# Will this change to a Trainium2 kernel pass its check?

The kernel runs 3 model parts in a row (internlm, longf, tinymoe) on the 8 cores of one Trainium2 chip. It is written with Tile and Bass and kept as a source tree under src/, which a build step joins into one file. The check builds it, runs it in the instruction-level simulator with the race detector on, and compares the outputs with a reference. The source before the change passes.

## The change

~~~diff
--- a/src/common/arena.py
+++ b/src/common/arena.py
@@ -18,7 +18,7 @@
     4: "q/k transposed of tiles 0..2, weights of a unit transposed; x1 transposed; norms; up, even",
     5: "scores, even units; internlm output, block 1; longf k of tile 0; longf up; gate, odd; added slices",
     6: "scores, odd units; longf q/v of tile 0; y0 turned back; longf down; up, odd",
-    7: "mix of a unit; gates of the expert layer; y0 of tile 0 turned back; longf down; rows of the expert layer (5 and 6 too); expert sum",
+    7: "mix of a unit; gates of the expert layer ahead of longf's units; y0 of tile 0 turned back; longf down; rows of the expert layer (5 and 6 too); expert sum",
 }
 class Places:
     def __init__(self, tensors):
--- a/src/longf/attend.py
+++ b/src/longf/attend.py
@@ -31,7 +31,8 @@
     return k.bank[7 - 4 * (u % 2)][0:64, 0:128]
 def mix_pe(k, u):
     t, h, n = where(u)
-    softmax.mix_pe(k, u, mix_bank(k, u), [k.t.vv[:, j, 64 * h : 64 * h + 64] for j in range(n // 128)], [(k.s.me, max(u - 1, FIRST_UNIT))])
+    free = [(k.s.gp, 3)] if u == FIRST_UNIT else [(k.s.me, max(u - 1, FIRST_UNIT))]
+    softmax.mix_pe(k, u, mix_bank(k, u), [k.t.vv[:, j, 64 * h : 64 * h + 64] for j in range(n // 128)], free)
 def mixed_dve(k, u):
     t, h, n = where(u)
     softmax.mixed(k, u, mix_bank(k, u), k.t.lmix[:, h, 128 * t : 128 * t + 128], k.nc.vector)
--- a/src/order/attention.py
+++ b/src/order/attention.py
@@ -3,15 +3,16 @@
 from src.longf import handover
 from src.longf import plan as lplan
 from src.longf import project as lproject
+from src.tinymoe import gates
 from src.tinymoe import plan as mplan
 def sp(k):
     plan.load(k)
     plan.load_output(k)
     lplan.load_heads(k)
+    mplan.load_small(k)
     plan.load_rest(k)
     mplan.load_pieces(k, 0, 1)
     lplan.load_small(k)
-    mplan.load_small(k)
     k.here = k.nc.sync.partition_id() == 0
 def pe(k):
     warm.ones_pe(k, 8, 6)
@@ -138,6 +139,7 @@
     attend.weigh_dve(k, 9)
     attend.mixed_dve(k, 8)
     attend.mixed_dve(k, 9)
+    gates.diagonal_dve(k)
     for b in range(3):
         output.block_dve(k, b)
 def pool(k):
--- a/src/order/longf.py
+++ b/src/order/longf.py
@@ -2,6 +2,7 @@
 from src.internlm import gather
 from src.internlm import output as first
 from src.longf import attend, handover, plan, project, scatter
+from src.tinymoe import gates
 from src.tinymoe import plan as mplan
 def sp(k):
     handover.out_sp(k)
@@ -12,6 +13,7 @@
 def pe(k):
     first.begin_pe(k, 1)
     first.early_pe(k)
+    gates.pe(k)
     for n in range(2):
         project.pe(k, n)
     warm.pe(k, 2, 7)
@@ -43,6 +45,7 @@
     for step, u in zip("xxtxttxxtxtt", (10, 11, 10, 12, 11, 12, 13, 14, 13, 15, 14, 15)):
         (attend.exp_act if step == "x" else attend.turned_act)(k, u)
 def dve(k):
+    gates.dve(k)
     for n in range(2):
         project.dve(k, n)
     steps = {"m": attend.max_dve, "w": attend.weigh_dve, "o": attend.mixed_dve}
--- a/src/order/mlp.py
+++ b/src/order/mlp.py
@@ -2,7 +2,7 @@
 from src.internlm import deliver
 from src.internlm import output as first
 from src.longf import finish, mlp, output, parts, plan, scatter
-from src.tinymoe import enter, gates
+from src.tinymoe import enter
 from src.tinymoe import plan as mplan
 def sp(k):
     scatter.out_sp(k)
@@ -20,7 +20,6 @@
     enter.sent_sp(k, (0, 1))
 def pe(k):
     first.late_pe(k)
-    gates.pe(k)
     output.begin_pe(k)
     first.begin_pe(k, 2)
     first.block_pe(k, 2, 7)
@@ -63,9 +62,7 @@
         enter.squares_act(k)
         enter.rms_act(k)
 def dve(k):
-    gates.diagonal_dve(k)
     first.dve(k, 1)
-    gates.dve(k)
     output.dve(k)
     mlp.turned_dve(k)
     first.dve(k, 2)
--- a/src/tinymoe/gates.py
+++ b/src/tinymoe/gates.py
@@ -1,11 +1,10 @@
 from src.common.types import ALU
-from src.longf.config import FIRST_UNIT, UNITS
+from src.internlm.config import UNITS
 from src.tinymoe.config import EXPERTS, TOKENS
 def diagonal_dve(k):
     dve, t, gp = k.nc.vector, k.t, k.s.gp
     k.stream.wait(dve, "gates")
     dve.wait_ge(k.s.idl, 16)
-    dve.wait_ge(k.s.xl, 1)
     dve.tensor_copy(t.gtf, t.gt).then_inc(gp, 1)
     dve.wait_ge(gp, 1)
     for e in range(EXPERTS):
@@ -14,7 +13,7 @@
 def pe(k):
     pe, t, s = k.nc.tensor, k.t, k.s
     pe.wait_ge(s.gp, 2)
-    pe.wait_ge(s.me, FIRST_UNIT + UNITS)
+    pe.wait_ge(s.me, UNITS)
     pe.matmul(k.bank[7][:, 0 : EXPERTS * TOKENS], t.ones[0:TOKENS, :], t.diag.rearrange("t e u -> t (e u)"), start=True, stop=True).then_inc(s.gq, 1)
 def dve(k):
     dve, t, s = k.nc.vector, k.t, k.s
--- a/src/tinymoe/plan.py
+++ b/src/tinymoe/plan.py
@@ -8,7 +8,7 @@
     "sg": (R2 + 19072, (128, 2, 4, 96), F32), "hid3": (R2 + 12928, (128, 2, 4, 96), BF),
     "got": (R4, (128, 8, 96), BF), "goth": (R4 + 1536, (64, 8, 96), BF), "gm": (R4 + 6400, (128, 12), BF), "gt": (R4 + 6432, (96, 5), BF),
     "gtf": (R4 + 6464, (96, 5), F32), "gb": (R4 + 6496, (128, 5, 96), F32), "xn": (R4 + 8416, (128, 384), BF), "hown": (R4 + 9184, (64, 12, 32), BF), "hx": (R1 + 14464, (64, 3, 12, 32), BF),
-    "tb": (R4 + 9952, (96, 192), BF), "onesf": (LAST, (64, 64), F32), "pickr": (LAST + 256, (64, 32), F32), "picked": (LAST + 384, (64, 12, 32), BF), "diag": (R2 + 3712, (96, 5, 96), BF),
+    "tb": (R4 + 9952, (96, 192), BF), "onesf": (LAST, (64, 64), F32), "pickr": (LAST + 256, (64, 32), F32), "picked": (LAST + 384, (64, 12, 32), BF), "diag": (R2 + 19072, (96, 5, 96), BF),
     **{f"piece{j}": (SLOTS[j % len(SLOTS)], (128, 4, 1536) if kind == "down" else (128, 12, 512), BF) for j, (kind, _) in enumerate(PIECES)},
 }
 LOCAL = "gp gq rq xs hp hw hr hs mg mu sl sb hd dw yy pd pa sm su".split()
~~~

## Review

The change moves the gates work earlier, shifts the tile diag to R2 + 19072, and reorders load_small. This look asks how src/tinymoe/gates.py orders its reads, writes and semaphores before the change, so that each hazard can be listed.

~~~text
$ cat -n src/tinymoe/gates.py | sed -n '1,60p'
1	from src.common.types import ALU
2	from src.longf.config import FIRST_UNIT, UNITS
3	from src.tinymoe.config import EXPERTS, TOKENS
4	def diagonal_dve(k):
5	    dve, t, gp = k.nc.vector, k.t, k.s.gp
6	    k.stream.wait(dve, "gates")
7	    dve.wait_ge(k.s.idl, 16)
8	    dve.wait_ge(k.s.xl, 1)
9	    dve.tensor_copy(t.gtf, t.gt).then_inc(gp, 1)
10	    dve.wait_ge(gp, 1)
11	    for e in range(EXPERTS):
12	        last = dve.tensor_scalar(t.diag[:, e], t.ident[0:TOKENS, 0:TOKENS], t.gtf[:, e : e + 1], None, ALU.mult)
13	    last.then_inc(gp, 1)
14	def pe(k):
15	    pe, t, s = k.nc.tensor, k.t, k.s
16	    pe.wait_ge(s.gp, 2)
17	    pe.wait_ge(s.me, FIRST_UNIT + UNITS)
18	    pe.matmul(k.bank[7][:, 0 : EXPERTS * TOKENS], t.ones[0:TOKENS, :], t.diag.rearrange("t e u -> t (e u)"), start=True, stop=True).then_inc(s.gq, 1)
19	def dve(k):
20	    dve, t, s = k.nc.vector, k.t, k.s
21	    dve.wait_ge(s.gq, 1)
22	    dve.tensor_copy(t.gb.rearrange("p e t -> p (e t)"), k.bank[7][:, 0 : EXPERTS * TOKENS]).then_inc(s.gp, 1)
~~~

gates.py lines 4 to 22 show that diagonal_dve waits xl of 1 on line 8 before it writes gtf and diag, and that pe waits on me before it writes bank 7. The change moves diag to R2 + 19072. This look asks where src/longf/plan.py places its tiles in R2.

~~~text
$ cat -n src/longf/plan.py | sed -n '1,70p'
1	from src.common.arena import C, R2
2	from src.common.stream import SHORT
3	from src.common.types import BF, F32
4	from src.longf.config import B_3, B_K, B_Q, B_V, HALF
5	PLACES = {
6	    "q": (R2, (128, 2, 256), BF), "kk": (R2 + 1024, (128, 2, 384), BF), "vv": (R2 + 2560, (128, 3, 192), BF),
7	    "lx": (R2 + 3712, (128, 2, 2, 3, 128), BF), "lown": (R2 + 8320, (128, 2, 3, 64), BF), "lmix": (R2 + 9088, (64, 3, 256), BF),
8	    "mixo": (R2 + 10624, (128, 6, 64), BF), "tmp": (R2 + 11392, (128, 384), F32), "x1": (R2 + 12928, (128, 384), F32),
9	    "x1b": (R2 + 14464, (128, 384), BF), "x1T": (R2 + 15232, (128, 3, 2, 64), BF), "xg": (R2 + 16000, (128, 4, 3, 2, 64), BF), "hid": (R2 + 19072, (128, 6, 256), BF),
10	    "part2": (R2 + 22144, (128, 2, 768), BF), "w3": (R2 + 22144, (128, 6, 128), BF), "got2": (R2 + 28288, (128, 4, 384), BF), "x1l": (R2 + 31360, (128, 384), BF),
11	    "y1b": (R2 + 34432, (128, 384), BF), "rows": (R2 + 35200, (128, 1536), BF), "vec": (R2 + 38272, (128, 4, 384), BF),
12	    "bn": (R2 + 41408, (128, 6), F32), "mv": (R2 + 41440, (128, 2), F32),
13	    "ln": (R2 + 41472, (128, 8), F32),
14	    "wq2": (C, (128, 6, 192), BF), "wk2": (C + 2304, (128, 6, 192), BF), "wv2": (C + 4608, (128, 6, 192), BF), "wo2": (C + 6912, (128, 6, 768), BF),
15	    "wu": (C + 16128, (128, 6, 768), BF), "wd": (C + 25344, (128, 6, 768), BF),
16	}
17	LOCAL = "lk lq ld la xl wj lo st pr rs ct xb xf xt xv up ge dn dc dd zz yb".split()
18	REMOTE = [*(f"x2r{l}{b}" for l in range(2) for b in range(3)), "x2h", *(f"x{n}{r}" for n in ("3r", "4b") for r in range(4)), "x4r", "y1r"]
19	SENT = ["x2s", "x2hs", "x3s", "x4s", "x4bs", "y1s"]
20	def load_heads(k):
21	    by_chunk = lambda n: k.ins["longf_" + n].rearrange("(h p c) n -> p h c n", h=2, c=3)
22	    heads = [(dst.rearrange("p (h c) n -> p h c n", h=2), by_chunk(n)) for dst, n in ((k.t.wq2, "w_q"), (k.t.wk2, "w_k"), (k.t.wv2, "w_v"))]
23	    k.stream.load("heads", *heads)
24	    parts = ((B_V, "b_v", 0, 192), (B_Q, "b_q", 0, 192), (B_K, "b_k", 0, 128), (B_3 + 64, "b_k", 128, 192))
25	    k.stream.load("biases", *((k.t.rows[64:65, at : at + hi - lo], k.ins["longf_" + n][lo:hi].unsqueeze(0)) for at, n, lo, hi in parts))
26	def load_small(k):
27	    t, ins = k.t, k.ins
28	    row = lambda n, lo, hi: ins["longf_" + n][lo:hi].unsqueeze(0)
29	    half = lambda n, h: row(n, HALF * h, HALF * h + HALF).to_broadcast([64, HALF])
30	    k.stream.load("bo", (t.rows[0:1, 768:1536], row("b_o", 0, 768)))
31	    k.stream.load("vec", *((t.vec[64 * h : 64 * h + 64, j], half(n, h)) for j, n in enumerate(("g_a", "b_a", "g_m", "b_m")) for h in range(2)))
32	    k.stream.load("bup", (t.rows[0:1, 0:768], row("b_up", 0, 768)))
33	    k.stream.load("bdown", (t.rows[32:33, 0:768], row("b_down", 0, 768)))
34	def load_rows(k, name, dst, source):
35	    src = k.ins["longf_" + source].rearrange("(c p) n -> p c n", p=128)
36	    k.stream.load(name, *((dst[:, c], src[:, c]) for c in range(6)), cut=SHORT)
37	def load_output(k):
38	    load_rows(k, "wo2", k.t.wo2, "w_o")
39	def load_up(k):
40	    load_rows(k, "wu", k.t.wu, "w_up")
41	def load_down(k):
42	    load_rows(k, "wd", k.t.wd, "w_down")
~~~

longf/plan.py has hid at the new offset of diag, and its line 9 ends xg where hid starts. The change moves diagonal_dve into the attention order. This look asks what comes before and after mixed_dve for unit 9 in src/order/attention.py.

~~~text
$ cat -n src/order/attention.py | sed -n '81,160p'
81	        if i == 2:
82	            norm.act(k, 4)
83	        attend.exp_act(k, u)
84	        attend.exp_act(k, u + 1)
85	        if i == 4:
86	            heads.act(k, 3)
87	        attend.turned_act(k, u)
88	        attend.turned_act(k, u + 1)
89	    attend.exp_act(k, 6)
90	    heads.act(k, 4)
91	    project.value_act(k, 4)
92	    attend.exp_act(k, 7)
93	    attend.turned_act(k, 6)
94	    attend.exp_act(k, 8)
95	    attend.turned_act(k, 7)
96	    attend.exp_act(k, 9)
97	    attend.turned_act(k, 8)
98	    attend.turned_act(k, 9)
99	def dve(k):
100	    for i in range(2):
101	        for b in range(2):
102	            turn.dve(k, i, b)
103	    project.products_dve(k, 0)
104	    turn.dve(k, 2, 0)
105	    turn.dve(k, 2, 1)
106	    for i in range(2, 5):
107	        u = 2 * (i - 2)
108	        project.products_dve(k, i - 1)
109	        if u:
110	            attend.mixed_dve(k, u - 1)
111	        attend.max_dve(k, u)
112	        attend.max_dve(k, u + 1)
113	        if i == 2:
114	            turn.dve(k, i + 1, 0)
115	        attend.weigh_dve(k, u)
116	        if i == 3:
117	            turn.dve(k, i + 1, 0)
118	        if i == 2:
119	            turn.dve(k, i + 1, 1)
120	        attend.weigh_dve(k, u + 1)
121	        if i == 3:
122	            turn.dve(k, i + 1, 1)
123	        if i < 4:
124	            attend.mixed_dve(k, u)
125	    project.products_dve(k, 4)
126	    project.sums(k, 4, 1, k.nc.vector)
127	    attend.mixed_dve(k, 4)
128	    attend.max_dve(k, 6)
129	    attend.max_dve(k, 7)
130	    attend.mixed_dve(k, 5)
131	    attend.weigh_dve(k, 6)
132	    attend.max_dve(k, 8)
133	    attend.weigh_dve(k, 7)
134	    attend.max_dve(k, 9)
135	    attend.mixed_dve(k, 6)
136	    attend.weigh_dve(k, 8)
137	    attend.mixed_dve(k, 7)
138	    attend.weigh_dve(k, 9)
139	    attend.mixed_dve(k, 8)
140	    attend.mixed_dve(k, 9)
141	    for b in range(3):
142	        output.block_dve(k, b)
143	def pool(k):
144	    consts.pool(k)
145	    for half in range(2):
146	        project.sums(k, 0, half, k.nc.gpsimd)
147	    for half in range(2):
148	        project.sums(k, 1, half, k.nc.gpsimd)
149	    for half in range(2):
150	        project.sums(k, 2, half, k.nc.gpsimd)
151	    gather.pool(k, 1)
152	    for half in range(2):
153	        project.sums(k, 3, half, k.nc.gpsimd)
154	    project.sums(k, 4, 0, k.nc.gpsimd)
155	    gather.pool(k, 2)
156	    lproject.join_pool(k)
157	    gather.pool(k, 3)
158	    gather.pool(k, 4)
159	    for b in range(3):
160	        handover.pool(k, b)
~~~

The change puts gates.pe after early_pe and gates.dve at the head of the vector list in src/order/longf.py. This look asks what every engine does in that phase and what touches bank 7 there.

~~~text
$ cat -n src/order/longf.py | sed -n '1,80p'
1	from src.common import warm
2	from src.internlm import gather
3	from src.internlm import output as first
4	from src.longf import attend, handover, plan, project, scatter
5	from src.tinymoe import plan as mplan
6	def sp(k):
7	    handover.out_sp(k)
8	    mplan.load_pieces(k, 1, 2)
9	    plan.load_output(k)
10	    mplan.load_pieces(k, 2, 3)
11	    plan.load_up(k)
12	def pe(k):
13	    first.begin_pe(k, 1)
14	    first.early_pe(k)
15	    for n in range(2):
16	        project.pe(k, n)
17	    warm.pe(k, 2, 7)
18	    for u in (10, 11, 12):
19	        attend.scores_pe(k, u)
20	    attend.turn_pe(k, 10)
21	    first.block_pe(k, 1, 5, 0, 6)
22	    attend.turn_pe(k, 11)
23	    attend.mix_pe(k, 10)
24	    first.block_pe(k, 1, 5, 6, 12)
25	    attend.turn_pe(k, 12)
26	    attend.mix_pe(k, 11)
27	    first.block_pe(k, 1, 5, 12, 16)
28	    attend.mix_pe(k, 12)
29	    for u in (13, 14, 15):
30	        attend.scores_pe(k, u)
31	    first.block_pe(k, 1, 6, 0, 4)
32	    attend.turn_pe(k, 13)
33	    first.block_pe(k, 1, 6, 4, 8)
34	    attend.turn_pe(k, 14)
35	    attend.mix_pe(k, 13)
36	    first.block_pe(k, 1, 6, 8, 12)
37	    attend.turn_pe(k, 15)
38	    attend.mix_pe(k, 14)
39	    attend.mix_pe(k, 15)
40	def act(k):
41	    for n in range(2):
42	        project.act(k, n)
43	    for step, u in zip("xxtxttxxtxtt", (10, 11, 10, 12, 11, 12, 13, 14, 13, 15, 14, 15)):
44	        (attend.exp_act if step == "x" else attend.turned_act)(k, u)
45	def dve(k):
46	    for n in range(2):
47	        project.dve(k, n)
48	    steps = {"m": attend.max_dve, "w": attend.weigh_dve, "o": attend.mixed_dve}
49	    for step, u in zip("mmwmwowoommwmwowoo", (10, 11, 10, 12, 11, 10, 12, 11, 12, 13, 14, 13, 15, 14, 13, 15, 14, 15)):
50	        steps[step](k, u)
51	def pool(k):
52	    handover.sent_pool(k)
53	    handover.halo_pool(k)
54	    gather.first_pool(k)
55	    scatter.pool(k)
56	PROGRAMS = (sp, pool, pe, act, dve)
~~~

gates.py increments gp three times, and the changed mix_pe waits for gp of 3 when u is FIRST_UNIT. This look asks which lines of src/ name gp, gq, idl, xl or me, so that each waiter and incrementer is known.

~~~text
$ grep -rnE 's\.(gp|gq|idl|xl|me)\b' src
src/tinymoe/gates.py:5:    dve, t, gp = k.nc.vector, k.t, k.s.gp
src/tinymoe/gates.py:7:    dve.wait_ge(k.s.idl, 16)
src/tinymoe/gates.py:8:    dve.wait_ge(k.s.xl, 1)
src/tinymoe/gates.py:16:    pe.wait_ge(s.gp, 2)
src/tinymoe/gates.py:17:    pe.wait_ge(s.me, FIRST_UNIT + UNITS)
src/tinymoe/gates.py:18:    pe.matmul(k.bank[7][:, 0 : EXPERTS * TOKENS], t.ones[0:TOKENS, :], t.diag.rearrange("t e u -> t (e u)"), start=True, stop=True).then_inc(s.gq, 1)
src/tinymoe/gates.py:21:    dve.wait_ge(s.gq, 1)
src/tinymoe/gates.py:22:    dve.tensor_copy(t.gb.rearrange("p e t -> p (e t)"), k.bank[7][:, 0 : EXPERTS * TOKENS]).then_inc(s.gp, 1)
src/internlm/turn.py:6:        pe.wait_ge(k.s.idl, 16)
src/internlm/attend.py:32:    softmax.mix_pe(k, u, k.bank[7][:, 0:128], [k.t.v[:, j] for j in range(i + 1)], [(k.s.ve, i + 1), (k.s.me, u)])
src/internlm/deliver.py:8:    pe.wait_ge(s.gp, 3)
src/internlm/gather.py:7:        g.wait_ge(s.me, GROUP * (i + 1))
src/internlm/gather.py:14:        g.wait_ge(s.me, GROUP)
src/common/consts.py:16:    k.nc.scalar.dma_start(k.t.ident, k.nc.inline_tensor(np.eye(128, dtype=ml_dtypes.bfloat16), name="identity")[:]).then_inc(k.s.idl, 16)
src/common/softmax.py:51:    copy(dst, mix).then_inc(k.s.me, 1)
src/longf/handover.py:24:        g.tensor_copy(t.lown, t.lx[:, l, :, :, lo : lo + 64]).then_inc(s.xl, 1)
src/longf/output.py:12:    pe.wait_ge(s.xl, 1)
src/longf/mlp.py:30:        pe.wait_ge(s.me, FIRST_UNIT + UNITS)
src/longf/attend.py:34:    softmax.mix_pe(k, u, mix_bank(k, u), [k.t.vv[:, j, 64 * h : 64 * h + 64] for j in range(n // 128)], [(k.s.me, max(u - 1, FIRST_UNIT))])
src/longf/scatter.py:7:        g.wait_ge(s.me, FIRST_UNIT + UNITS)
src/longf/scatter.py:14:    k.nc.sync.wait_ge(k.s.me, FIRST_UNIT + UNITS)
~~~

The grep prints deliver.py line 8 as a further waiter on gp of 3. The hazards now are: the bank 7 copy in gates.dve against warm.pe(k, 2, 7); deliver.py line 8, whose gp of 3 no longer follows me of 16; diag against hid. What does warm.pe write in which bank?

~~~text
$ cat -n src/common/warm.py | sed -n '1,40p'
1	def ones_pe(k, count, bank):
2	    k.nc.tensor.wait_ge(k.s.con, 1)
3	    rows = k.t.ones.unsqueeze(1).to_broadcast([128, 4, 128])
4	    for _ in range(count):
5	        k.nc.tensor.matmul(k.bank[bank], k.t.ones, rows, start=True, stop=True)
6	def pe(k, count, bank):
7	    rows = k.t.ident.unsqueeze(1).to_broadcast([128, 4, 128])
8	    for _ in range(count):
9	        k.nc.tensor.matmul(k.bank[bank], k.t.ident, rows, start=True, stop=True)
~~~

src/order/longf.py runs project.pe for 0 and 1, then warm.pe(k, 2, 7). This look asks whether project.pe waits on the vector engine after gates.dve, before that warm call, and which banks it uses.

~~~text
$ cat -n src/longf/project.py | sed -n '1,75p'
1	from src.common.matmul import accumulate
2	from src.common.types import ACT, ALU
3	from src.longf.config import B_3, B_K, B_Q, B_V, CHUNKS, SCALE, X_IN
4	ORDER = (1, 0)
5	KBANK, QBANK = (2, 5), (3, 6)
6	def join_pool(k):
7	    g, t = k.nc.gpsimd, k.t
8	    k.stream.wait(g, "heads")
9	    for n, w in enumerate((t.wq2, t.wk2)):
10	        g.tensor_copy(t.w3[:, :, 64 * n : 64 * n + 64], w[:, :, 128:192]).then_inc(k.s.wj, 1)
11	def pe(k, n):
12	    pe, t, s, l = k.nc.tensor, k.t, k.s, ORDER[n]
13	    if n == 0:
14	        k.stream.wait(pe, "heads", "biases")
15	        pe.wait_ge(s.ex, 10)
16	        pe.wait_ge(s.yb0, 3)
17	        pe.wait_ge(s.wj, 2)
18	    ones, row = t.ones[64:65, :], lambda at, lo, hi: t.rows[64:65, at + lo : at + hi]
19	    kacc, qacc = k.bank[KBANK[n]], k.bank[QBANK[n]]
20	    biases = [(kacc[:, 0:128], row(B_K, 0, 128), ones), (kacc[:, 128:256], row(B_3, 0, 128), ones), (qacc[:, 0:128], row(B_Q, 0, 128), ones), (qacc[:, 128:320], ones, row(B_V, 0, 192))]
21	    for j, (out, left, right) in enumerate(biases):
22	        pe.matmul(out, left, right, start=j % 2 == 0, stop=False, skip_group_check=True)
23	    x = [t.lx[:, l, c // 3, c % 3] for c in range(CHUNKS)]
24	    order = [c + h for c in range(3) for h in (0, 3)]
25	    for n, c in enumerate(order):
26	        if n % 2 == 0:
27	            pe.wait_ge(getattr(s, f"x2r{l}{c}"), X_IN)
28	        ends = n == CHUNKS - 1
29	        pe.matmul(kacc[:, 0:128], t.wk2[:, c, 0:128], x[c], start=False, stop=ends, skip_group_check=True)
30	        last = pe.matmul(kacc[:, 128:256], t.w3[:, c], x[c], start=False, stop=ends, skip_group_check=True)
31	    last.then_inc(s.lk, 1)
32	    accumulate(pe, qacc[:, 0:128], ((t.wq2[:, c, 0:128], x[c]) for c in order), new=False)
33	    accumulate(pe, qacc[:, 128:320], ((x[c], t.wv2[:, c]) for c in order), new=False).then_inc(s.lq, 1)
34	def dve(k, n):
35	    dve, t, l, acc = k.nc.vector, k.t, ORDER[n], k.bank[KBANK[n]]
36	    here = slice(128 * l, 128 * l + 128)
37	    dve.wait_ge(k.s.lk, n + 1)
38	    dve.tensor_copy(t.kk[:, 0, here], acc[:, 0:128])
39	    dve.tensor_copy(t.kk[0:64, 1, here], acc[64:128, 128:256])
40	    dve.tensor_scalar(t.q[0:64, 1, here], acc[0:64, 128:256], SCALE, None, ALU.mult).then_inc(k.s.ld, 1)
41	def act(k, n):
42	    a, t, l, acc = k.nc.scalar, k.t, ORDER[n], k.bank[QBANK[n]]
43	    a.wait_ge(k.s.lq, n + 1)
44	    a.activation(t.q[:, 0, 128 * l : 128 * l + 128], acc[:, 0:128], ACT.Copy, scale=SCALE)
45	    a.copy(t.vv[:, l], acc[:, 128:320]).then_inc(k.s.la, 1)
~~~

project.py lines 11 to 33 wait ex, yb0, wj and x2r, so a wait on gates.dve before warm.pe(k, 2, 7) is not seen there. deliver.py line 8 waits gp of 3, which in the old order came after me of 16 on the tensor engine and in the changed order comes before. This look asks which bank deliver.pe writes and what else it waits for.

~~~text
$ cat -n src/internlm/deliver.py | sed -n '1,45p'
1	from src.common.exchange import send
2	from src.common.routes import CORES, EIGHT, IDS, rank, to_any
3	from src.internlm.config import BLOCKS, FIRST, MIX1_OUT, columns_of, tile_of
4	from src.internlm.gather import sent_first
5	def pe(k):
6	    pe, t, s = k.nc.tensor, k.t, k.s
7	    pe.wait_ge(s.ys, 2)
8	    pe.wait_ge(s.gp, 3)
9	    for src, bank, n in ((t.yT, 6, 128), (t.yT0, 7, FIRST)):
10	        for b in range(BLOCKS):
11	            last = pe.transpose(k.bank16[bank][0:n, 128 * b : 128 * b + 128], src[:, b], t.ident)
12	        last.then_inc(s.nt, 1)
13	def act(k):
14	    a, t, s = k.nc.scalar, k.t, k.s
15	    a.wait_ge(s.x1s, MIX1_OUT)
16	    sent_first(k, a)
17	    for n, (dst, bank, rows) in enumerate(((t.yn, 6, 128), (t.yn0, 7, FIRST))):
18	        a.wait_ge(s.nt, n + 1)
19	        src = k.bank16[bank][0:rows]
20	        a.copy(dst[:, 0:384].rearrange("t (q b) -> t b q", b=3), src[:, 0:384].rearrange("t (b q) -> t b q", b=3))
21	        a.copy(dst[:, 384:1024], src[:, 384:1024]).then_inc(s.nv, 1)
22	def pool(k, ranks):
23	    g, t, s = k.nc.gpsimd, k.t, k.s
24	    for arm in g.switch_core_id(n=IDS):
25	        me = rank(arm)
26	        if me not in ranks:
27	            continue
28	        g.wait_ge(s.nv, 2)
29	        first = FIRST * (tile_of(me) - 1)
30	        for lo, at, n in columns_of(me):
31	            send(g, to_any(arm, 0), t.y0[128 * tile_of(me) : 128 * tile_of(me) + 128, lo : lo + n], t.yn[:, at : at + n], s.y0r, s.y0s)
32	            send(g, to_any(arm, 0), t.y0[first : first + FIRST, lo : lo + n], t.yn0[:, at : at + n], s.y0r, s.y0s)
33	def arrived_sp(k):
34	    sp, s = k.nc.sync, k.s
35	    sp.wait_ge(s.y0s, EIGHT * 4)
36	    for arm in sp.switch_core_id(n=IDS):
37	        if rank(arm) == 0:
38	            sp.wait_ge(s.y0r, EIGHT * CORES * 4)
39	    sp.clobber_nop([sp.lower_ap(k.t.y0)])
40	    sp.nop().then_inc(s.y0d, 1)
41	def rest_sp(k):
42	    for arm in k.nc.sync.switch_core_id(n=IDS):
43	        if rank(arm) == 0:
44	            k.nc.sync.wait_ge(k.s.pa, 2)
~~~

src/order/mlp.py runs late_pe, begin_pe and block_pe around the removed gates.pe. This look asks which banks src/internlm/output.py uses and what its tensor and vector steps wait for.

~~~text
$ cat -n src/internlm/output.py | sed -n '1,80p'
1	from src.common.matmul import accumulate
2	from src.common.routes import IDS, rank
3	from src.internlm.config import BLOCKS, CHUNKS, FIRST, MIX0_IN, MIX1_IN, STEPS, UNITS, block
4	LAST = (6, 7)
5	def blocks(k, n):
6	    lo, hi, bank = STEPS[n]
7	    return k.bank[bank][:, 0 : 128 * (hi - lo)].rearrange("p (b t) -> p b t", t=128)
8	def one(k, n, b):
9	    return blocks(k, n)[:, b - STEPS[n][0]] if n else k.bank[STEPS[0][2][b]][:, 0:128]
10	def first_blocks(k):
11	    return k.bank[STEPS[2][2]][:, 128 : 128 + FIRST * BLOCKS].rearrange("p (b t) -> p b t", t=FIRST)
12	def begin_pe(k, n):
13	    pe, t, s, (lo, hi, _) = k.nc.tensor, k.t, k.s, STEPS[n]
14	    if n == 0:
15	        k.stream.wait(pe, "xo", "wo_first")
16	        pe.wait_ge(s.ex, UNITS)
17	    elif n == 1:
18	        k.stream.wait(pe, "wo_rest")
19	        pe.wait_ge(s.te, UNITS)
20	    else:
21	        pe.wait_ge(s.ys, 1)
22	    for b in range(lo, hi):
23	        pe.matmul(one(k, n, b), block(t.xo, b), t.ident, start=n == 0 or b == lo, stop=False, skip_group_check=True)
24	    if n == 0:
25	        pe.wait_ge(s.x1r1, MIX1_IN)
26	def block_pe(k, n, b, first=0, end=CHUNKS):
27	    t = k.t
28	    pairs = ((block(t.wo[:, c], b), t.mixT[:, c // 2, c % 2]) for c in range(first, end))
29	    last = accumulate(k.nc.tensor, one(k, n, b), pairs, new=False, done=end == CHUNKS)
30	    if n == 0:
31	        last.then_inc(k.s.ob, 1)
32	    return last
33	def early_pe(k):
34	    for arm in k.nc.tensor.switch_core_id(n=IDS):
35	        for b in (3, 4) if rank(arm) not in LAST else ():
36	            block_pe(k, 1, b)
37	def late_pe(k):
38	    for arm in k.nc.tensor.switch_core_id(n=IDS):
39	        for b, lo in ((6, 12), (3, 0), (4, 0)) if rank(arm) in LAST else ((6, 12),):
40	            last = block_pe(k, 1, b, lo)
41	        last.then_inc(k.s.oo, 1)
42	def first_pe(k, lo, hi):
43	    pe, t, y = k.nc.tensor, k.t, first_blocks(k)
44	    if lo == 0:
45	        pe.wait_ge(k.s.x1r0, MIX0_IN)
46	    for b in range(lo, hi):
47	        x, ident = block(t.xo0, b), t.ident[0:FIRST, 0:FIRST]
48	        pe.matmul(y[:, b], x, ident, start=False, stop=False, skip_group_check=True)
49	        last = accumulate(pe, y[:, b], ((block(t.wo[:, c], b), t.mixT0[:, c // 2, c % 2]) for c in range(CHUNKS)), new=False)
50	    if hi == BLOCKS:
51	        last.then_inc(k.s.oo, 1)
52	def block_dve(k, b):
53	    dve, s = k.nc.vector, k.s
54	    dve.wait_ge(s.ob, b + 1)
55	    dve.tensor_copy(k.t.yT[:, b], one(k, 0, b)).then_inc(s.yb0, 1)
56	def dve(k, n):
57	    dve, t, (lo, hi, _) = k.nc.vector, k.t, STEPS[n]
58	    dve.wait_ge(k.s.oo, n)
59	    last = dve.tensor_copy(t.yT[:, lo:hi], blocks(k, n))
60	    if n == 2:
61	        last = dve.tensor_copy(t.yT0, first_blocks(k))
62	    last.then_inc(k.s.ys, 1)
~~~

longf/mlp.py line 30 waits me of 16. This look asks what its steps wait for and whether hid is ordered there.

~~~text
$ cat -n src/longf/mlp.py | sed -n '1,70p'
1	from src.common.exchange import send_all
2	from src.common.matmul import accumulate
3	from src.common.routes import IDS, order, rank
4	from src.common.types import ACT
5	from src.longf.config import CHUNKS, FIRST_UNIT, HALF, HIDDEN, MATES, UNITS, X1_IN
6	ROWS = (2, 3, 5)
7	def turn_pe(k):
8	    pe, s = k.nc.tensor, k.s
9	    pe.wait_ge(s.te, FIRST_UNIT + UNITS)
10	    pe.wait_ge(s.xb, 1)
11	    for c in range(3):
12	        last = pe.transpose(k.bank16[4][:, 128 * c : 128 * c + 128], k.t.x1b[:, 128 * c : 128 * c + 128], k.t.ident)
13	    last.then_inc(s.xt, 1)
14	def turned_dve(k):
15	    k.nc.vector.wait_ge(k.s.xt, 1)
16	    k.nc.vector.tensor_copy(k.t.x1T.rearrange("p c h t -> p (c h t)"), k.bank16[4][:, 0:HALF]).then_inc(k.s.xv, 1)
17	def share_pool(k):
18	    g, t, s = k.nc.gpsimd, k.t, k.s
19	    for arm in g.switch_core_id(n=IDS):
20	        g.wait_ge(s.xv, 1)
21	        me = rank(arm)
22	        own = (t.xg[:, me % MATES].rearrange("p c h t -> p (c h t)"), t.x1T.rearrange("p c h t -> p (c h t)"), 0)
23	        send_all(g, arm, {peer: [own] for peer in order(me)[::2]}, s.x4r, s.x4s)
24	def out_sp(k):
25	    k.nc.sync.wait_ge(k.s.xv, 1)
26	def up_pe(k, q):
27	    pe, t, s, acc = k.nc.tensor, k.t, k.s, k.bank[ROWS[q]]
28	    if q == 0:
29	        k.stream.wait(pe, "bup", "wu")
30	        pe.wait_ge(s.me, FIRST_UNIT + UNITS)
31	    for f in range(2):
32	        lo = 128 * (2 * q + f)
33	        ones = t.ones[0:1, :].unsqueeze(1).to_broadcast([1, 2, 128])
34	        pe.matmul(acc[:, 256 * f : 256 * f + 256], t.rows[0:1, lo : lo + 128], ones, start=f == 0, stop=False, skip_group_check=True)
35	    if q == 0:
36	        pe.wait_ge(s.x4r, X1_IN)
37	    for f in range(2):
38	        lo = 128 * (2 * q + f)
39	        pairs = ((t.wu[:, c, lo : lo + 128], t.xg[:, :, c % 3, c // 3]) for c in range(CHUNKS))
40	        last = accumulate(pe, acc[:, 256 * f : 256 * f + 256], pairs, new=False)
41	    last.then_inc(s.up, 1)
42	def gelu_act(k, q):
43	    k.nc.scalar.wait_ge(k.s.up, q + 1)
44	    k.nc.scalar.activation(k.t.hid[:, 2 * q : 2 * q + 2].rearrange("p f t -> p (f t)"), k.bank[ROWS[q]], ACT.Gelu_apprx_tanh).then_inc(k.s.ge, 1)
45	def output_of(k, tile):
46	    return k.every[:, 6 * tile : 6 * tile + 2].rearrange("p b n -> p (b n)")[:, 0:768]
47	def down_pe(k, tile, q):
48	    pe, t, s, y = k.nc.tensor, k.t, k.s, output_of(k, tile)
49	    parts = ((0, 512), (512, 768))
50	    if q == 0:
51	        if tile == 0:
52	            pe.wait_ge(s.xf, 1)
53	            pe.wait_ge(s.ys, 2)
54	            k.stream.wait(pe, "bdown", "wd")
55	        else:
56	            pe.wait_ge(s.nv, 2)
57	        for lo, hi in parts:
58	            pe.matmul(y[:, lo:hi], t.quarter[32:33, :], t.rows[32:33, lo:hi], start=True, stop=False, skip_group_check=True)
59	    pe.wait_ge(s.ge, q + 1)
60	    for f in (2 * q, 2 * q + 1):
61	        for lo, hi in parts:
62	            last = pe.matmul(y[:, lo:hi], t.hid[:, f, 128 * tile : 128 * tile + 128], t.wd[:, f, lo:hi], start=False, stop=f == HIDDEN - 1, skip_group_check=True)
63	    if q == 2:
64	        last.then_inc(s.dn, 1)
~~~

project.py line 27 waits x2r; its arrivals could order the warm call after gates.dve if the senders depend on gates.dve. This look asks what src/longf/handover.py waits for before it sends x2r.

~~~text
$ cat -n src/longf/handover.py | sed -n '1,60p'
1	from src.common.exchange import send_all
2	from src.common.routes import IDS, order, rank
3	from src.internlm.config import tile_of
4	from src.longf.config import HALO, LOCAL_TILE, LOCAL_TOKEN, X_IN, X_OUT
5	def pool(k, b):
6	    g, t, s = k.nc.gpsimd, k.t, k.s
7	    for arm in g.switch_core_id(n=IDS):
8	        g.wait_ge(s.yb0, b + 1)
9	        me = rank(arm)
10	        l = LOCAL_TILE[me // 4][tile_of(me)]
11	        send_all(g, arm, {peer: [(t.lx[:, l, me % 2, b], t.yT[:, b], 0)] for peer in order(me)[::2]}, getattr(s, f"x2r{l}{b}"), s.x2s)
12	def halo_pool(k):
13	    g, t, s = k.nc.gpsimd, k.t, k.s
14	    for arm in g.switch_core_id(n=IDS):
15	        g.wait_ge(s.ld, 1)
16	        g.wait_ge(s.la, 1)
17	        me = rank(arm)
18	        inner = [(t.kk[:, 0, 256:384], t.kk[:, 0, 128:256], 0), (t.kk[0:64, 1, 256:384], t.kk[0:64, 1, 128:256], 0), (t.vv[:, 2], t.vv[:, 1], 0)]
19	        send_all(g, arm, {me ^ 4: inner}, s.x2h, s.x2hs)
20	        for l in range(2):
21	            for b in range(3):
22	                g.wait_ge(getattr(s, f"x2r{l}{b}"), X_IN)
23	        l, lo = divmod(LOCAL_TOKEN[me], 128)
24	        g.tensor_copy(t.lown, t.lx[:, l, :, :, lo : lo + 64]).then_inc(s.xl, 1)
25	def out_sp(k):
26	    for arm in k.nc.sync.switch_core_id(n=IDS):
27	        if rank(arm) < 4:
28	            k.nc.sync.wait_ge(k.s.yb0, 3)
29	        else:
30	            k.nc.sync.wait_ge(k.s.ld, 1)
31	            k.nc.sync.wait_ge(k.s.la, 1)
32	def halo_out_sp(k):
33	    k.nc.sync.wait_ge(k.s.x2hs, HALO)
34	def sent_pool(k):
35	    k.nc.gpsimd.wait_ge(k.s.x2s, X_OUT)
~~~

handover.py lines 8 to 11 send x2r after yb0, an attention count, so x2r does not rest on gates.dve. This look asks which docs lines describe a race detector.

~~~text
$ grep -rnE '\b[Rr]ace (detector|detection|checker)|\bdata race|happens-before|detect_race' docs
(library or docs, not printed)
~~~

02-psum.md line 206 says that two engines' unordered accesses to one PSUM bank and quadrant are reported. For the bank 7 copy, no wait read between gates.pe and warm.pe(k, 2, 7) names gp or any count after gates.dve. deliver.pe is covered by ys of 2. Does the simulator report the copy against the warm matmuls?

## Verdict

1. The change runs gates.pe before project.pe and gates.dve at the head of longf's vector list; diag moves to R2 + 19072.
2. diag against hid: xg ends at 16000 + 4*3*2*64*2 = 19072. The hid write (longf/mlp.py 43-44) waits up, which the tensor engine raises after gates.pe. Closed.
3. No blocking cycle was found: gates.pe needs gp of 2 and me of 10, both raised in the attention vector list.
4. deliver.py line 8: gp of 3 no longer implies me of 16, but line 7 waits ys of 2, raised by first.dve after longf's vector list. up_pe waits me of 16 itself. Closed.
5. mix_pe(10) waits gp of 3, so it follows the bank 7 copy. gp is raised by three vector instructions in order. Closed.
6. Heaviest: src/order/longf.py line 17, warm.pe(k, 2, 7), writes all of bank 7 (warm.py 6-9) without a wait. It was safe after yb0 of 3 (project.py 16), which followed mixed_dve(9). Now gates.dve reads bank 7 after that count. project.pe waits streams, ex, yb0, wj and x2r; x2r is sent after yb0 (handover.py 8-11). None follows gates.dve; gp of 3 is awaited only later, in mix_pe(10). The copy and the warm matmuls are unordered: a data race.

Forecast: data race.

## The check

~~~text
tile_stack_internlm_longf_tinymoe.py: 44 modules, 1685 lines
E   concourse.bass_interp.WorkerRaceCondition: Worker process crashed during simulation: 4 (exit code 1)
E   Worker 4 raised bass_rust.PsumBankConflict: PSUM bank conflict (core 3): PE WRITE(banks) and the earlier DVE READ(banks) both use PSUM bank 7, partitions 0-31, and nothing orders them: the earlier instruction is DVE instruction #81 and engine PE is only synchronized with DVE instructions through #80. Two engines may not access one 2048-byte PSUM bank within the same 32-partition quadrant at the same time, reads included and whether or not their bytes overlap (here partitions 0-127 on DVE and 0-127 on PE): the bank is one single-ported RAM per partition and the hardware does not arbitrate. On trn2 the NEFF runs to completion and NRT reports TRAINIUM_NC_ERROR_TYPE_PSUM_COLLISION (NRT_EXEC_COMPLETED_WITH_ERR, code 1004), a colliding read can return corrupted data and a colliding Activation or DVE write is mostly dropped; measured for every pairing of a PE write, an Activation read or write and a DVE read or write in one block, clean across quadrants and across banks. Order the two with a semaphore wait, or put them on different banks. (neuron-cc's scheduler fences such pairs, in a p
E   Prior Instruction I-15214 : DVE TensorCopy wait:S[go1]>=1 out=[dt.float32@timed_kernel/gb_175_set:[[480, 128], [1, 480]]] in=[dt.float32@banks_set+3584:[[4096, 128], [1, 480]]]  update:S[gp]++1 layer=timed_kernel
E   Current Instruction I-15064 :  PE Matmult out=[dt.float32@banks_set+3584:[[4096, 128], [1, 512]]] in=[dt.bfloat16@timed_kernel/ident_94_set:[[128, 128], [0, 4], [1, 128]], dt.bfloat16@timed_kernel/ident_94_set:[[128, 128], [1, 128]]] start_tensor_calc=True stop_tensor_calc=True tile_size=(128, 128) tile_position=(0, 0)  layer=timed_kernel
E   Prior READ AP: PhysicalAccessPattern(ap=[[4096, 128], [1, 480]], offset=3584, dtype=dt.float32, dynamic_ap_info=None, memref='banks', memsetref='banks_set', shape_register=None, bass_ap=None)
E   Current WRITE AP: PhysicalAccessPattern(ap=[[4096, 128], [1, 512]], offset=3584, dtype=dt.float32, dynamic_ap_info=None, memref='banks', memsetref='banks_set', shape_register=None, bass_ap=None)
E   Prior Instruction Traceback:
E     File "test_sim_stack_internlm_longf_tinymoe.py", line 1161, in test_tile_stack_internlm_longf_tinymoe
E       _rtest()
E     File "test_sim_stack_internlm_longf_tinymoe.py", line 867, in test_tile_stack_internlm_longf_tinymoe
E       _ret = tile_stack_internlm_longf_tinymoe_kernel(tc, ins, outs)
E     File "src/main.py:45, in tile_stack_internlm_longf_tinymoe_kernel
E       section(k, name, programs, begun and getattr(k.s, begun), {n: getattr(k.s, sem) for n, sem in outputs.items()})
E     File "src/main.py:25, in section
E       program(k)
E     File "src/order/longf.py:48, in order_longf__dve
E       tinymoe_gates__dve(k)
E     File "src/tinymoe/gates.py:21, in tinymoe_gates__dve
E       dve.tensor_copy(t.gb.rearrange("p e t -> p (e t)"), k.bank[7][:, 0 : tinymoe_config__EXPERTS * tinymoe_config__TOKENS]).then_inc(s.gp, 1)
E   Current Instruction Traceback:
E     File "test_sim_stack_internlm_longf_tinymoe.py", line 1161, in test_tile_stack_internlm_longf_tinymoe
E       _rtest()
E     File "test_sim_stack_internlm_longf_tinymoe.py", line 867, in test_tile_stack_internlm_longf_tinymoe
E       _ret = tile_stack_internlm_longf_tinymoe_kernel(tc, ins, outs)
E     File "src/main.py:45, in tile_stack_internlm_longf_tinymoe_kernel
E       section(k, name, programs, begun and getattr(k.s, begun), {n: getattr(k.s, sem) for n, sem in outputs.items()})
E     File "src/main.py:25, in section
E       program(k)
E     File "src/order/longf.py:19, in order_longf__pe
E       common_warm__pe(k, 2, 7)
E     File "src/common/warm.py:9, in common_warm__pe
E       k.nc.tensor.matmul(k.bank[bank], k.t.ident, rows, start=True, stop=True)
1 failed
~~~

## Finding the cause

The run reported the warm matmuls at src/order/longf.py line 19 against the gates.dve copy on bank 7, with the tensor engine ordered one vector instruction short. The cure is a wait or another bank, and the removed me of 16 should stay harmless. This look asks which lines name warm.pe, STEPS and layernorm's bank.

~~~text
$ grep -rnE 'warm\.(ones_)?pe\(|STEPS =|common import .*layernorm|^ROWS|def pair_pe|k\.bank(16)?\[' src
src/tinymoe/gates.py:17:    pe.matmul(k.bank[7][:, 0 : EXPERTS * TOKENS], t.ones[0:TOKENS, :], t.diag.rearrange("t e u -> t (e u)"), start=True, stop=True).then_inc(s.gq, 1)
src/tinymoe/gates.py:21:    dve.tensor_copy(t.gb.rearrange("p e t -> p (e t)"), k.bank[7][:, 0 : EXPERTS * TOKENS]).then_inc(s.gp, 1)
src/tinymoe/down.py:4:    return k.bank[BANK[g]][:, 0 : 3 * TOKENS]
src/tinymoe/experts.py:5:    return k.bank[BANK[kind][e % 2]][:, 0 : BLOCKS * TOKENS]
src/tinymoe/reduce.py:21:    pe, t, y = k.nc.tensor, k.t, k.bank[5][0:TOKENS, 0:SLICE]
src/tinymoe/reduce.py:31:    k.nc.vector.tensor_copy(k.t.tb, k.bank[5][0:TOKENS, 0:SLICE]).then_inc(k.s.su, 1)
src/tinymoe/reduce.py:32:    k.nc.vector.tensor_copy(k.t.y2[:, 0:SLICE], k.bank[5][0:TOKENS, 0:SLICE]).then_inc(k.s.su, 1)
src/tinymoe/config.py:9:ROWS_IN, ROWS_OUT = 2, 8 * 2
src/tinymoe/enter.py:13:        warm.pe(k, 0 if rank(arm) < SOURCES else count, bank)
src/tinymoe/enter.py:17:def pair_pe(k):
src/tinymoe/enter.py:20:    k.nc.tensor.matmul(k.bank[4][:, 388:389], k.t.pair, k.t.ln[:, 4:5], start=True, stop=True).then_inc(k.s.rq, 1)
src/tinymoe/enter.py:24:    root.act(k, rq, 2, k.bank[4][:, 388:389], t.ln[:, 5:6], t.ln[:, 6:7], 1.0 / HALF, t.eps6)
src/tinymoe/enter.py:32:            out = k.bank[7][32 * h : 32 * h + 32, ROWS * c : ROWS * c + ROWS]
src/tinymoe/enter.py:39:    return k.bank[4][0:64, 392 : 392 + ROWS]
src/tinymoe/enter.py:46:    k.nc.vector.tensor_copy(k.t.picked.rearrange("p c t -> p (c t)"), k.bank[7][0:64, 0 : ROWS * CHUNKS]).then_inc(k.s.hw, 1)
src/tinymoe/enter.py:69:        pe.matmul(k.bank[5 + r][:, 0 : ROWS * CHUNKS], t.rep[0:64, :], t.hx[:, r], start=True, stop=True).then_inc(s.hr, 1)
src/tinymoe/enter.py:75:        rows = k.bank[5 + r][:, 0 : ROWS * CHUNKS].rearrange("p (c t) -> p c t", c=CHUNKS)
src/internlm/turn.py:13:            last = pe.transpose(k.bank16[b][:, 128 * c : 128 * c + 128], chunks[:, 8 * b + c], t.ident)
src/internlm/turn.py:23:    dve.tensor_tensor(t.hT[:, i % 2, 8 * b : 8 * b + 8], k.bank16[b].rearrange("p (c t) -> p c t", c=8), gain, ALU.mult).then_inc(k.s.xe, 1)
src/internlm/config.py:10:STEPS = ((0, 3, (0, 5, 2)), (3, 7, 1), (7, 8, 1))
src/internlm/output.py:7:    return k.bank[bank][:, 0 : 128 * (hi - lo)].rearrange("p (b t) -> p b t", t=128)
src/internlm/output.py:9:    return blocks(k, n)[:, b - STEPS[n][0]] if n else k.bank[STEPS[0][2][b]][:, 0:128]
src/internlm/output.py:11:    return k.bank[STEPS[2][2]][:, 128 : 128 + FIRST * BLOCKS].rearrange("p (b t) -> p b t", t=FIRST)
src/internlm/project.py:6:    pe, t, acc = k.nc.tensor, k.t, k.bank[2 + i % 2]
src/internlm/project.py:28:    heads = k.bank[2 + i % 2][:, 0:384].rearrange("t (h e) -> t h e", h=3)
src/internlm/project.py:44:    a.activation(t.v[:, i], k.bank[2 + i % 2][:, 384:512], ACT.Copy, scale=t.rms[:, i : i + 1]).then_inc(k.s.ve, 1)
src/internlm/attend.py:6:        return i, g, 128 * (i + 1), k.bank[5 + g], k.bank16[4]
src/internlm/attend.py:8:    return i, g, 640, two.rearrange("p b n -> p (b n)"), k.bank16[1 if g else 4]
src/internlm/attend.py:32:    softmax.mix_pe(k, u, k.bank[7][:, 0:128], [k.t.v[:, j] for j in range(i + 1)], [(k.s.ve, i + 1), (k.s.me, u)])
src/internlm/attend.py:35:    mix, mine = k.bank[7][:, 0:128], k.t.mine[:, i]
src/internlm/deliver.py:11:            last = pe.transpose(k.bank16[bank][0:n, 128 * b : 128 * b + 128], src[:, b], t.ident)
src/internlm/deliver.py:19:        src = k.bank16[bank][0:rows]
src/internlm/heads.py:4:    return k.bank16[4 if i < 3 else 1][:, 0:384].rearrange("e (h t) -> e h t", h=3)
src/common/warm.py:5:        k.nc.tensor.matmul(k.bank[bank], k.t.ones, rows, start=True, stop=True)
src/common/warm.py:9:        k.nc.tensor.matmul(k.bank[bank], k.t.ident, rows, start=True, stop=True)
src/common/layernorm.py:8:def pair_pe(k, r):
src/common/layernorm.py:12:    return k.bank[4][:, 384:386]
src/order/experts.py:10:    warm.pe(k, 2, 2)
src/order/experts.py:17:    warm.pe(k, 7, 3)
src/order/longf.py:19:    warm.pe(k, 2, 7)
(72 lines in all)
~~~

layernorm's own steps also run on the tensor engine where gates.pe was removed. This look asks what src/common/layernorm.py waits for before it writes PSUM.

~~~text
$ cat -n src/common/layernorm.py | sed -n '1,60p'
1	from src.common import root
2	from src.common.types import ALU
3	def stats_dve(k, r, src):
4	    dve, t, st = k.nc.vector, k.t, k.s.st
5	    dve.bn_stats(t.bn, src).then_inc(st, 1)
6	    dve.wait_ge(st, 4 * r + 1)
7	    dve.bn_aggr(t.mv, t.bn).then_inc(st, 1)
8	def pair_pe(k, r):
9	    k.nc.tensor.wait_ge(k.s.st, 4 * r + 2)
10	    k.nc.tensor.matmul(paired(k), k.t.pair, k.t.mv, start=True, stop=True).then_inc(k.s.pr, 1)
11	def paired(k):
12	    return k.bank[4][:, 384:386]
13	def spread_dve(k, r):
14	    dve, t, st = k.nc.vector, k.t, k.s.st
15	    dve.wait_ge(k.s.pr, r + 1)
16	    dve.tensor_tensor(t.ln[:, 0:1], t.mv[:, 0:1], paired(k)[:, 0:1], ALU.subtract).then_inc(st, 1)
17	    dve.wait_ge(st, 4 * r + 3)
18	    dve.scalar_tensor_tensor(t.ln[:, 1:2], t.ln[:, 0:1], t.ln[:, 0:1], paired(k)[:, 1:2], ALU.mult, ALU.add).then_inc(st, 1)
19	def deviation_act(k, r):
20	    t, rs = k.t, k.s.rs
21	    k.nc.scalar.wait_ge(k.s.st, 4 * r + 4)
22	    root.act(k, rs, 2 * r, t.ln[:, 1:2], t.ln[:, 2:3], t.ln[:, 3:4], 1.0, t.eps5)
23	def centre_dve(k, src, gain):
24	    k.nc.vector.scalar_tensor_tensor(k.t.tmp, src, paired(k)[:, 0:1], gain, ALU.subtract, ALU.mult).then_inc(k.s.ct, 1)
25	def scale_dve(k, r, count, dst, bias):
26	    k.nc.vector.wait_ge(k.s.ct, count)
27	    k.nc.vector.wait_ge(k.s.rs, 2 * r + 2)
28	    return k.nc.vector.scalar_tensor_tensor(dst, k.t.tmp, k.t.ln[:, 3:4], bias, ALU.mult, ALU.add)
~~~

The patch is to stand beside line 19 of the changed src/order/longf.py. This look asks how the tensor and vector lists of that file read now.

~~~text
$ cat -n src/order/longf.py | sed -n '1,60p'
1	from src.common import warm
2	from src.internlm import gather
3	from src.internlm import output as first
4	from src.longf import attend, handover, plan, project, scatter
5	from src.tinymoe import gates
6	from src.tinymoe import plan as mplan
7	def sp(k):
8	    handover.out_sp(k)
9	    mplan.load_pieces(k, 1, 2)
10	    plan.load_output(k)
11	    mplan.load_pieces(k, 2, 3)
12	    plan.load_up(k)
13	def pe(k):
14	    first.begin_pe(k, 1)
15	    first.early_pe(k)
16	    gates.pe(k)
17	    for n in range(2):
18	        project.pe(k, n)
19	    warm.pe(k, 2, 7)
20	    for u in (10, 11, 12):
21	        attend.scores_pe(k, u)
22	    attend.turn_pe(k, 10)
23	    first.block_pe(k, 1, 5, 0, 6)
24	    attend.turn_pe(k, 11)
25	    attend.mix_pe(k, 10)
26	    first.block_pe(k, 1, 5, 6, 12)
27	    attend.turn_pe(k, 12)
28	    attend.mix_pe(k, 11)
29	    first.block_pe(k, 1, 5, 12, 16)
30	    attend.mix_pe(k, 12)
31	    for u in (13, 14, 15):
32	        attend.scores_pe(k, u)
33	    first.block_pe(k, 1, 6, 0, 4)
34	    attend.turn_pe(k, 13)
35	    first.block_pe(k, 1, 6, 4, 8)
36	    attend.turn_pe(k, 14)
37	    attend.mix_pe(k, 13)
38	    first.block_pe(k, 1, 6, 8, 12)
39	    attend.turn_pe(k, 15)
40	    attend.mix_pe(k, 14)
41	    attend.mix_pe(k, 15)
42	def act(k):
43	    for n in range(2):
44	        project.act(k, n)
45	    for step, u in zip("xxtxttxxtxtt", (10, 11, 10, 12, 11, 12, 13, 14, 13, 15, 14, 15)):
46	        (attend.exp_act if step == "x" else attend.turned_act)(k, u)
47	def dve(k):
48	    gates.dve(k)
49	    for n in range(2):
50	        project.dve(k, n)
51	    steps = {"m": attend.max_dve, "w": attend.weigh_dve, "o": attend.mixed_dve}
52	    for step, u in zip("mmwmwowoommwmwowoo", (10, 11, 10, 12, 11, 10, 12, 11, 12, 13, 14, 13, 15, 14, 13, 15, 14, 15)):
53	        steps[step](k, u)
54	def pool(k):
55	    handover.sent_pool(k)
56	    handover.halo_pool(k)
57	    gather.first_pool(k)
58	    scatter.pool(k)
59	PROGRAMS = (sp, pool, pe, act, dve)
~~~

The longf list shows only the project.pe calls between gates.pe on line 16 and warm.pe(k, 2, 7) on line 19, and their waits cover no count raised by gates.dve. In layernorm.py line 9 pair_pe waits st before it writes bank 4. In the grep, which stopped at 40 of 72 lines, STEPS is config.py line 10. Does a wait for gp of 3 ahead of line 19 let the kernel pass?

The PsumBankConflict names bank 7: the DVE copy of gates.dve (src/tinymoe/gates.py line 21) raises gp, and no wait for that count holds back the PE matmul of warm.pe (src/common/warm.py line 9), called as warm.pe(k, 2, 7) on src/order/longf.py line 19. The tensor engine was ordered with vector instructions through #80, and the copy is #81. Before the change the gates work ran in the mlp section, so the last vector read of bank 7 ahead of the warm call was that of mixed_dve(9), which yb0 of 3 in project.pe covers. The change moved gates.pe to line 16 and gates.dve to line 48 of src/order/longf.py, so the copy comes after that count, and the tensor engine first awaits its gp of 3 in mix_pe(10), which stands after the warm matmuls in the tensor list.

~~~diff
--- a/src/order/longf.py
+++ b/src/order/longf.py
@@ -16,6 +16,7 @@
     gates.pe(k)
     for n in range(2):
         project.pe(k, n)
+    k.nc.tensor.wait_ge(k.s.gp, 3)
     warm.pe(k, 2, 7)
     for u in (10, 11, 12):
         attend.scores_pe(k, u)
~~~

The kernel will likely pass: gates.dve raises gp to 3 after the bank 7 copy and needs gates.pe, which stands ahead on the tensor engine, so the new wait orders the copy before the warm matmuls and closes no cycle.

~~~text
tile_stack_internlm_longf_tinymoe.py: 44 modules, 1686 lines
Relative error of output 0 in the simulator: 3.439e-03
Relative error of output 1 in the simulator: 5.693e-03
Relative error of output 2 in the simulator: 6.909e-03
1 passed
~~~

## Why

The change put gates.pe ahead of project.pe and gates.dve at the head of the vector list in src/order/longf.py. The vector copy in gates.dve reads bank 7 and raises gp to 3, while warm.pe(k, 2, 7) writes that bank with no wait of its own. The yb0 of 3 awaited in project.pe is raised ahead of the copy, and the tensor engine first awaits gp of 3 later, in mix_pe(10). The run stopped with PsumBankConflict: PE was synchronized with DVE through #80, and the copy was #81. With one added wait for gp of 3 before the warm call, the kernel passed. In these versions the warm write to bank 7 held when a count awaited before it covered the last vector read ahead of it (yb0 before the change, gp at the end), and failed when none did.

Read before the verdict: src/tinymoe/gates.py:1-60, src/longf/plan.py:1-70, src/order/attention.py:81-160, src/order/longf.py:1-80, src/common/warm.py:1-40, src/longf/project.py:1-75, src/internlm/deliver.py:1-45, src/internlm/output.py:1-80, src/longf/mlp.py:1-70, src/longf/handover.py:1-60.
